# Will this change to a Trainium2 kernel pass its check?

The kernel runs 3 model parts in a row (gemma1b, dsv2, olmo1) on the 8 cores of one Trainium2 chip. It is written with Tile and Bass and kept as a source tree under src/, which a build step joins into one file. The check builds it, runs it in the instruction-level simulator with the race detector on, and compares the outputs with a reference. The source before the change passes.

## The change

~~~diff
--- a/src/common/exchange.py
+++ b/src/common/exchange.py
@@ -21,10 +21,10 @@
     phys = logical_to_physical_core_id(arm.logical - arm.logical % 8 + rank, arm.node_id_4)
     to = PhysicalAddress.from_phys(phys, node_id=arm.node_id_4)
     return to.pnc, to.rid, get_dma_mask_from_physical(int(arm) % 128, phys)
-def to_rank0(tc, every, mine):
+def to_rank0(tc, every, mine, stream):
     nc = tc.nc
     nc.sync.dma_start(every[0], mine)
-    with tc.collective(replica_groups=CHIP, shared_outs=[every[:]], sems=1, stream="rows") as cc:
+    with tc.collective(replica_groups=CHIP, shared_outs=[every[:]], sems=1, stream=stream) as cc:
         (arrived,) = cc.sems
         for arm in tc.SwitchCoreId(engines=[mybir.EngineType.Pool], n=128):
             rank = arm.logical % 8
--- a/src/common/stream.py
+++ b/src/common/stream.py
@@ -22,8 +22,8 @@
     def run(self, batches):
         for loads in batches:
             self.batch(*loads)
-def columns(tensor, source, count, dst=None):
+def pieces(tensor, source, cuts, dst=None):
     dst = tensor[:] if dst is None else dst
-    step = source.shape[2] // count
-    return [(tensor, source[:, :, at : at + step], dst[:, :, at : at + step]) for at in range(0, source.shape[2], step)]
+    edges = [0, *cuts, source.shape[1]]
+    return [(tensor, source[:, a:z, :], dst[:, a:z, :]) for a, z in zip(edges, edges[1:])]
 
--- a/src/dsv2/ffn.py
+++ b/src/dsv2/ffn.py
@@ -25,9 +25,9 @@
 def first(env, m):
     nc, b = env.nc, env.banks
     with env.lanes.section("dsv2.ffn", [m.hall2, m.gate, m.up, m.down, m.act, m.hida, m.hidb, m.parta, *b[:7]]) as s:
-        nc.gpsimd.memset(m.hida[:, 5, :], 0.0)
-        clear = s.pool.up(nc.gpsimd.memset(m.hidb[:, 5, :], 0.0))
-        nc.vector.wait_ge(s.pool.sem, clear)
+        nc.vector.memset(m.hida[:, 5, :], 0.0)
+        clear = s.dve.up(nc.vector.memset(m.hidb[:, 5, :], 0.0))
+        nc.vector.wait_ge(s.dve.sem, clear)
         ready = _lift(nc, s, m, b[0:3], TILES_ROWS, m.hida, 0, FIRST, env.stream.tick)
         nc.scalar.preload_act_table_set(LOG_EXP)
         _lower(nc, s, m, b[3:7], range(TILES), m.hida, m.parta, ready, 8 * FIRST)
--- a/src/dsv2/layer.py
+++ b/src/dsv2/layer.py
@@ -1,8 +1,8 @@
-from src.common.stream import columns
+from src.common.stream import pieces
 def rows(env, name):
     return env.ins["dsv2_" + name].rearrange("(k p) n -> p k n", p=128)
 def attention_loads(env, m):
-    return [[(w, rows(env, name))] for w, name in ((m.wkv, "w_kv"), (m.wq, "w_q"), (m.lift, "w_lift"), (m.wo, "w_o"))]
+    return {name: [(w, rows(env, name))] for w, name in ((m.wkv, "w_kv"), (m.wq, "w_q"), (m.lift, "w_lift"), (m.wo, "w_o"))}
 def pack(env, m):
     nc = env.nc
     with env.lanes.section("dsv2.pack", [m.wq, m.wkv, m.wqr, m.wkr]) as s:
@@ -12,10 +12,8 @@
         s.pool.up(nc.gpsimd.tensor_copy(m.wqr[:].rearrange("p k (h e) -> p k h e", h=2), q))
 def lift_loads(env, m):
     body = lambda t: t[:, : 16 * 684].rearrange("p (k n) -> p k n", k=16)
-    return [[(m.gate, rows(env, "w_gate"), body(m.gate))], columns(m.up, rows(env, "w_up"), 2, body(m.up))]
+    return [*pieces(m.gate, rows(env, "w_gate"), (4, 8, 12), body(m.gate)), (m.up, rows(env, "w_up"), body(m.up))]
 def lower_loads(env, m):
     down = env.ins["dsv2_w_down"]
-    body = down[:640, :].rearrange("(k p) n -> p k n", p=128)
-    parts = [*columns(m.down, body, 4, m.down[:, :5, :]), (m.down, down[640:, :], m.down[:44, 5, :])]
-    return [parts[:2], parts[2:]]
+    return [(m.down, down[:640, :].rearrange("(k p) n -> p k n", p=128), m.down[:, :5, :]), (m.down, down[640:, :], m.down[:44, 5, :])]
 
--- a/src/dsv2/output.py
+++ b/src/dsv2/output.py
@@ -7,6 +7,6 @@
     with lanes.section("dsv2.rows", [m.y1t, c.ident, m.nat, b[4], b[5]]) as s:
         leave.rows(nc, s, b[4:6], c.ident, lambda k: m.y1t[:, k, :], OWN, TILES, m.nat)
     every = nc.dram_tensor("y1_all", [8, OWN, WIDTH], BF16)
-    to_rank0(tc, every, m.nat[:OWN, :])
+    to_rank0(tc, every, m.nat[:OWN, :], "y1")
     return every, lambda: nc.sync.dma_start(out.rearrange("(j c) d -> c j d", c=8), every[:, :, :])
 
--- a/src/dsv2/plan.py
+++ b/src/dsv2/plan.py
@@ -37,7 +37,7 @@
     "hall2": (A + 3328, [128, 8, 16, 32], BF16),
     "act": (A + 34560, [128, 3, 208], F32),
     "hida": (A + 19744, [128, 6, 48], BF16),
-    "hidb": (A + 20736, [128, 6, 208], BF16),
+    "hidb": (A, [128, 6, 208], BF16),
     "parta": (A + 23232, [128, 8, 16, 6], BF16),
     "sumsa": (A + 24768, [128, 8, 16, 6], BF16),
     "partb": (A + 37920, [128, 8, 16, 26], BF16),
--- a/src/gemma1b/layer.py
+++ b/src/gemma1b/layer.py
@@ -1,12 +1,10 @@
-from src.common.stream import columns
 from src.gemma1b.config import HIDDEN_TILES
 def rows(env, name):
     return env.ins["gemma1b_" + name].rearrange("(k p) n -> p k n", p=128)
 def attention_loads(env, m):
     return [[(w, rows(env, name))] for w, name in ((m.wk, "w_k"), (m.wv, "w_v"), (m.wq, "w_q"), (m.wo, "w_o"))]
 def lift_loads(env, m):
-    up = columns(m.up, rows(env, "w_up"), 2)
-    return [[(m.gate, rows(env, "w_gate"))], [up[0]], [up[1]]]
+    return [[(m.gate, rows(env, "w_gate"))], [(m.up, rows(env, "w_up"))]]
 def lower_loads(env, m):
     down = env.ins["gemma1b_w_down"]
     full = len(HIDDEN_TILES) - 1
--- a/src/gemma1b/output.py
+++ b/src/gemma1b/output.py
@@ -2,11 +2,12 @@
 from src.common.arena import BF16
 from src.common.exchange import to_rank0
 from src.gemma1b.config import OWN, TILES, WIDTH
-def run(env, m, out):
-    tc, nc, lanes, c, b = env.tc, env.nc, env.lanes, env.c, env.banks
-    with lanes.section("gemma.rows", [c.y0t, c.ident, m.nat, b[4], b[5]]) as s:
-        leave.rows(nc, s, b[4:6], c.ident, lambda k: c.y0t[:, k, :], OWN, TILES, m.nat)
-    every = nc.dram_tensor("y0_all", [8, OWN, WIDTH], BF16)
-    to_rank0(tc, every, m.nat[:OWN, :])
-    return lambda: nc.sync.dma_start(out.rearrange("(j c) d -> c j d", c=8), every[:, :, :])
+def rows(env, m):
+    c, b = env.c, env.banks
+    with env.lanes.section("gemma.rows", [c.y0t, c.ident, m.nat, b[4], b[5]]) as s:
+        leave.rows(env.nc, s, b[4:6], c.ident, lambda k: c.y0t[:, k, :], OWN, TILES, m.nat)
+def send(env, m, out):
+    every = env.nc.dram_tensor("y0_all", [8, OWN, WIDTH], BF16)
+    to_rank0(env.tc, every, m.nat[:OWN, :], "y0")
+    return lambda: env.nc.sync.dma_start(out.rearrange("(j c) d -> c j d", c=8), every[:, :, :])
 
--- a/src/gemma1b/queries.py
+++ b/src/gemma1b/queries.py
@@ -9,6 +9,8 @@
         for part in range(2):
             for k in range(TILES):
                 last = nc.tensor.matmul(b[5 + part][:, :Q], m.wq[:, k, 128 * part : 128 * part + 128], m.hq[:, :, k, :], start=k == 0, stop=k == TILES - 1)
+                if part + k == 0:
+                    env.stream.tick()
             ready.append(s.pe.up(last))
         lo, hi = b[5][:, :Q], b[6][:, :Q]
         view = lambda ap: ap.rearrange("p (c t) -> p c t", c=8)
--- a/src/olmo1/layer.py
+++ b/src/olmo1/layer.py
@@ -1,11 +1,11 @@
 def loads(env, m):
     rows = lambda name: env.ins["olmo1_" + name].rearrange("(k p) n -> p k n", p=128)
     cache = lambda name: env.ins["olmo1_" + name].rearrange("b h s e -> s (b h) e")
-    wo = rows("w_o")
-    return [[load] for load in (
-        (m.k, cache("k_past")),
-        (m.wq, rows("w_q")), (m.wk, rows("w_k")), (m.wv, rows("w_v")),
-        (m.v, cache("v_past")),
-        (m.wo0, wo[:, 0:8, :]), (m.wo1, wo[:, 8:16, :]),
-    )]
+    k, wo = cache("k_past"), rows("w_o")
+    return {
+        "k0": [(m.k, k[:, :48, :], m.k[:, :48, :])], "k1": [(m.k, k[:, 48:, :], m.k[:, 48:, :])],
+        "qkv": [(m.wq, rows("w_q")), (m.wk, rows("w_k")), (m.wv, rows("w_v"))],
+        "v": [(m.v, cache("v_past"))],
+        "wo": [(m.wo0, wo[:, 0:8, :]), (m.wo1, wo[:, 8:16, :])],
+    }
 
--- a/src/schedule.py
+++ b/src/schedule.py
@@ -41,24 +41,26 @@
     o = env.arena.lay("olmo", o_plan.TABLE)
     t = setup.place(nc, env.arena)
     with tc.manual_schedule():
-        gemma_attention(env, g, t)
-        more = gemma_ffn(env, g, d)
-        dsv2_attention(env, d, g, more)
-        store0 = dsv2_out(env, d, g, o, outs)
+        gemma_attention(env, g, d, t)
+        gemma_ffn(env, g, d)
+        dsv2_attention(env, d, g)
+        dsv2_out(env, d, g, o)
         d_ffn.first(env, d)
         env.stream.gate()
-        env.stream.run(o_layer.loads(env, o)[2:])
-        y1, store1 = tail(env, d, o, outs)
+        more = o_layer.loads(env, o)
+        env.stream.batch(*more["k1"])
+        env.stream.batch(*more["qkv"])
+        store0, y1, store1 = tail(env, g, d, o, outs, more)
         o_output.clear(env, o)
         on_rank0(tc, lambda: (store0(), o_output.residual(env, o, y1), store1()))
         o_output.finish(env, o, outs[2])
-def gemma_attention(env, g, t):
-    nc, tc = env.nc, env.tc
+def gemma_attention(env, g, d, t):
+    nc, tc, stream = env.nc, env.tc, env.stream
     setup.load_first(nc, env.ins, env.c, t)
     pid = nc.sync.partition_id()
     g_entry.load(nc, env.ins, g, pid)
     setup.load_own(nc, env.ins, env.c, t, pid)
-    env.stream.run(g_layer.attention_loads(env, g))
+    stream.run(g_layer.attention_loads(env, g))
     nc.scalar.preload_act_table_set(LOG_EXP)
     with Round(tc, [g.hq[:], g.kvall[:], g.ysums[:], g.hall[:]]) as r:
         setup.fill_first(nc, env.lanes, env.arena, env.c, t)
@@ -69,27 +71,31 @@
         setup.load_rest(nc, env.ins, env.c, t)
         setup.mask(nc, env.lanes, env.c, t)
         g_queries.run(env, g)
-        env.stream.gate()
-        env.stream.run(g_layer.lift_loads(env, g))
+        stream.gate()
+        stream.run(g_layer.lift_loads(env, g))
         g_scores.run(env, g)
         g_mix.run(env, g)
         r.scatter(2, g.yhead[:])
         g_attn_out.run(env, g)
-        env.stream.gate()
-        env.stream.run(g_layer.lower_loads(env, g))
+        stream.gate()
+        more = d_layer.attention_loads(env, d)
+        stream.batch(*more["w_o"], *more["w_lift"])
         r.gather(3, g.h2[:])
         setup.fill_rest(nc, env.lanes, env.arena, env.c, t)
 def gemma_ffn(env, g, d):
+    stream = env.stream
     g_ffn.lift(env, g)
-    env.stream.gate()
-    env.stream.run(d_layer.attention_loads(env, d))
+    stream.gate()
+    stream.run(g_layer.lower_loads(env, g))
+    more = d_layer.attention_loads(env, d)
+    stream.batch(*more["w_kv"])
+    stream.batch(*more["w_q"])
     d_ffn.prepare(env, d)
-    first, *more = d_layer.lift_loads(env, d)
-    env.stream.batch(*first)
+    stream.batch(d_layer.lift_loads(env, d)[0])
     g_ffn.lower(env, g)
-    return more
-def dsv2_attention(env, d, g, more):
-    nc, tc = env.nc, env.tc
+def dsv2_attention(env, d, g):
+    nc, tc, stream = env.nc, env.tc, env.stream
+    more = d_layer.lift_loads(env, d)
     with Round(tc, [g.sumsa[:], d.hall[:], d.latall[:]]) as r:
         r.scatter(0, g.parta[:])
         d_layer.pack(env, d)
@@ -97,8 +103,8 @@
         g_ffn.lift_piece(env, g, 0, 4)
         nc.scalar.preload_act_table_set(LOG_EXP)
         g_fold.run(env, g, second=False)
-        env.stream.gate()
-        env.stream.run(more)
+        stream.gate()
+        stream.batch(*more[1:3])
         d_entry.run(env, d)
         r.gather(1, d.h[:])
         d_latent.run(env, d)
@@ -107,26 +113,25 @@
         g_ffn.lift_piece(env, g, 4, 7)
         nc.scalar.preload_act_table_set(LOG_EXP)
         d_queries.run(env, d)
-        env.stream.gate()
+        stream.gate()
+        stream.batch(*more[3:])
         d_ffn.prepare_lower(env, d)
-        env.stream.run(d_layer.lower_loads(env, d))
+        stream.batch(*d_layer.lower_loads(env, d))
         d_keys.run(env, d)
     d_scores.run(env, d)
     d_mix.run(env, d)
-def dsv2_out(env, d, g, o, outs):
+def dsv2_out(env, d, g, o):
     with Round(env.tc, [d.sums[:], d.hall2[:], g.sumsb[:]]) as r:
         r.scatter(0, d.part[:])
-        env.stream.run(o_layer.loads(env, o)[:1])
         g_ffn.lower_piece(env, g, 0, 9)
         r.scatter(2, g.partb[:])
         d_attn_out.run(env, d)
         env.stream.gate()
-        env.stream.run(o_layer.loads(env, o)[1:2])
+        env.stream.batch(*o_layer.loads(env, o)["k0"])
         r.gather(1, d.h[:])
         o_cache.run(env, o, 0, 48)
         g_fold.run(env, g, second=True)
-    return g_output.run(env, g, outs[0])
-def tail(env, d, o, outs):
+def tail(env, g, d, o, outs, more):
     nc, tc = env.nc, env.tc
     with Round(tc, [d.sumsa[:], o.hall[:], o.mixall[:], d.sumsb[:]]) as r:
         r.scatter(0, d.parta[:])
@@ -134,8 +139,12 @@
         d_ffn.lift_piece(env, d, 0, 2)
         nc.scalar.preload_act_table_set(LOG_EXP)
         d_fold.run(env, d, second=False)
+        env.stream.gate()
+        env.stream.batch(*more["v"])
+        env.stream.batch(*more["wo"])
         o_entry.run(env, o, d.y1t)
         r.gather(1, o.h[:])
+        g_output.rows(env, g)
         nc.scalar.preload_act_table_set(SILU)
         d_ffn.lift_piece(env, d, 2, 6)
         nc.scalar.preload_act_table_set(LOG_EXP)
@@ -148,5 +157,6 @@
         r.gather(2, o.mix[:])
         d_fold.run(env, d, second=True)
         o_output.project(env, o)
-    return d_output.run(env, d, outs[1])
+    store0 = g_output.send(env, g, outs[0])
+    return store0, *d_output.run(env, d, outs[1])
 
~~~

## Review

The diff reorders stream batches, moves hidb to offset A, and splits g_output. This look asks how src/schedule.py orders sections, gates and rounds before the change.

~~~text
$ cat -n src/schedule.py | sed -n '1,80p'
1	import src.dsv2.attn_out as d_attn_out
2	import src.dsv2.entry as d_entry
3	import src.dsv2.ffn as d_ffn
4	import src.dsv2.fold as d_fold
5	import src.dsv2.keys as d_keys
6	import src.dsv2.latent as d_latent
7	import src.dsv2.layer as d_layer
8	import src.dsv2.mix as d_mix
9	import src.dsv2.output as d_output
10	import src.dsv2.plan as d_plan
11	import src.dsv2.queries as d_queries
12	import src.dsv2.scores as d_scores
13	import src.gemma1b.attn_out as g_attn_out
14	import src.gemma1b.entry as g_entry
15	import src.gemma1b.ffn as g_ffn
16	import src.gemma1b.fold as g_fold
17	import src.gemma1b.keys as g_keys
18	import src.gemma1b.layer as g_layer
19	import src.gemma1b.mix as g_mix
20	import src.gemma1b.output as g_output
21	import src.gemma1b.plan as g_plan
22	import src.gemma1b.queries as g_queries
23	import src.gemma1b.scores as g_scores
24	import src.olmo1.cache as o_cache
25	import src.olmo1.entry as o_entry
26	import src.olmo1.layer as o_layer
27	import src.olmo1.mix as o_mix
28	import src.olmo1.output as o_output
29	import src.olmo1.plan as o_plan
30	import src.olmo1.scores as o_scores
31	import src.olmo1.token as o_token
32	from src.common import setup
33	from src.common.consts import GELU, LOG_EXP, SILU
34	from src.common.env import Env
35	from src.common.exchange import Round, on_rank0
36	def run(tc, ins, outs, stack):
37	    nc = tc.nc
38	    env = Env(tc, ins, stack)
39	    g = env.arena.lay("gemma", g_plan.TABLE)
40	    d = env.arena.lay("dsv2", d_plan.TABLE)
41	    o = env.arena.lay("olmo", o_plan.TABLE)
42	    t = setup.place(nc, env.arena)
43	    with tc.manual_schedule():
44	        gemma_attention(env, g, t)
45	        more = gemma_ffn(env, g, d)
46	        dsv2_attention(env, d, g, more)
47	        store0 = dsv2_out(env, d, g, o, outs)
48	        d_ffn.first(env, d)
49	        env.stream.gate()
50	        env.stream.run(o_layer.loads(env, o)[2:])
51	        y1, store1 = tail(env, d, o, outs)
52	        o_output.clear(env, o)
53	        on_rank0(tc, lambda: (store0(), o_output.residual(env, o, y1), store1()))
54	        o_output.finish(env, o, outs[2])
55	def gemma_attention(env, g, t):
56	    nc, tc = env.nc, env.tc
57	    setup.load_first(nc, env.ins, env.c, t)
58	    pid = nc.sync.partition_id()
59	    g_entry.load(nc, env.ins, g, pid)
60	    setup.load_own(nc, env.ins, env.c, t, pid)
61	    env.stream.run(g_layer.attention_loads(env, g))
62	    nc.scalar.preload_act_table_set(LOG_EXP)
63	    with Round(tc, [g.hq[:], g.kvall[:], g.ysums[:], g.hall[:]]) as r:
64	        setup.fill_first(nc, env.lanes, env.arena, env.c, t)
65	        g_entry.run(env, g)
66	        r.scatter(0, g.hmine[:])
67	        g_keys.run(env, g)
68	        r.gather(1, g.kvo[:])
69	        setup.load_rest(nc, env.ins, env.c, t)
70	        setup.mask(nc, env.lanes, env.c, t)
71	        g_queries.run(env, g)
72	        env.stream.gate()
73	        env.stream.run(g_layer.lift_loads(env, g))
74	        g_scores.run(env, g)
75	        g_mix.run(env, g)
76	        r.scatter(2, g.yhead[:])
77	        g_attn_out.run(env, g)
78	        env.stream.gate()
79	        env.stream.run(g_layer.lower_loads(env, g))
80	        r.gather(3, g.h2[:])
~~~

Lines 36 to 80 show the old order through most of the Gemma attention round; gates stand at lines 49, 72 and 78, and none before the attention loads of line 61. This look asks how the rest of src/schedule.py runs, in particular dsv2_attention, dsv2_out and tail.

~~~text
$ cat -n src/schedule.py | sed -n '80,155p'
80	        r.gather(3, g.h2[:])
81	        setup.fill_rest(nc, env.lanes, env.arena, env.c, t)
82	def gemma_ffn(env, g, d):
83	    g_ffn.lift(env, g)
84	    env.stream.gate()
85	    env.stream.run(d_layer.attention_loads(env, d))
86	    d_ffn.prepare(env, d)
87	    first, *more = d_layer.lift_loads(env, d)
88	    env.stream.batch(*first)
89	    g_ffn.lower(env, g)
90	    return more
91	def dsv2_attention(env, d, g, more):
92	    nc, tc = env.nc, env.tc
93	    with Round(tc, [g.sumsa[:], d.hall[:], d.latall[:]]) as r:
94	        r.scatter(0, g.parta[:])
95	        d_layer.pack(env, d)
96	        nc.scalar.preload_act_table_set(GELU)
97	        g_ffn.lift_piece(env, g, 0, 4)
98	        nc.scalar.preload_act_table_set(LOG_EXP)
99	        g_fold.run(env, g, second=False)
100	        env.stream.gate()
101	        env.stream.run(more)
102	        d_entry.run(env, d)
103	        r.gather(1, d.h[:])
104	        d_latent.run(env, d)
105	        r.gather(2, d.lat[:])
106	        nc.scalar.preload_act_table_set(GELU)
107	        g_ffn.lift_piece(env, g, 4, 7)
108	        nc.scalar.preload_act_table_set(LOG_EXP)
109	        d_queries.run(env, d)
110	        env.stream.gate()
111	        d_ffn.prepare_lower(env, d)
112	        env.stream.run(d_layer.lower_loads(env, d))
113	        d_keys.run(env, d)
114	    d_scores.run(env, d)
115	    d_mix.run(env, d)
116	def dsv2_out(env, d, g, o, outs):
117	    with Round(env.tc, [d.sums[:], d.hall2[:], g.sumsb[:]]) as r:
118	        r.scatter(0, d.part[:])
119	        env.stream.run(o_layer.loads(env, o)[:1])
120	        g_ffn.lower_piece(env, g, 0, 9)
121	        r.scatter(2, g.partb[:])
122	        d_attn_out.run(env, d)
123	        env.stream.gate()
124	        env.stream.run(o_layer.loads(env, o)[1:2])
125	        r.gather(1, d.h[:])
126	        o_cache.run(env, o, 0, 48)
127	        g_fold.run(env, g, second=True)
128	    return g_output.run(env, g, outs[0])
129	def tail(env, d, o, outs):
130	    nc, tc = env.nc, env.tc
131	    with Round(tc, [d.sumsa[:], o.hall[:], o.mixall[:], d.sumsb[:]]) as r:
132	        r.scatter(0, d.parta[:])
133	        nc.scalar.preload_act_table_set(SILU)
134	        d_ffn.lift_piece(env, d, 0, 2)
135	        nc.scalar.preload_act_table_set(LOG_EXP)
136	        d_fold.run(env, d, second=False)
137	        o_entry.run(env, o, d.y1t)
138	        r.gather(1, o.h[:])
139	        nc.scalar.preload_act_table_set(SILU)
140	        d_ffn.lift_piece(env, d, 2, 6)
141	        nc.scalar.preload_act_table_set(LOG_EXP)
142	        o_token.run(env, o)
143	        o_cache.run(env, o, 48, 96)
144	        d_ffn.lower_piece(env, d, 0, 16)
145	        r.scatter(3, d.partb[:])
146	        o_scores.run(env, o)
147	        o_mix.run(env, o)
148	        r.gather(2, o.mix[:])
149	        d_fold.run(env, d, second=True)
150	        o_output.project(env, o)
151	    return d_output.run(env, d, outs[1])
~~~

The diff moves hidb of src/dsv2/plan.py from A + 20736 to A. This look asks what the whole table places at A and who else lies in those bytes.

~~~text
$ cat -n src/dsv2/plan.py | sed -n '1,60p'
1	from src.common.arena import BF16, F32, WEIGHT as W, WORK as A
2	TABLE = {
3	    "wkv": (W + 69312, [128, 16, 576], BF16),
4	    "wq": (W + 87744, [128, 16, 384], BF16),
5	    "wqr": (W + 100032, [128, 16, 128], BF16),
6	    "lift": (W + 104128, [128, 4, 512], BF16),
7	    "wo": (W + 108224, [128, 2, 2048], BF16),
8	    "gate": (W + 116416, [128, 11040], BF16),
9	    "up": (W, [128, 11040], BF16),
10	    "down": (W + 22080, [128, 6, 2048], BF16),
11	    "wkr": (A + 25152, [128, 16, 128], BF16),
12	    "hall": (W + 138496, [128, 8, 16, 32], BF16),
13	    "xg": (A + 13280, [128, 16, 32], F32),
14	    "sq": (A + 15328, [128, 16, 32], BF16),
15	    "lv": (A + 13280, [128, 4, 256], BF16),
16	    "h": (A + 16352, [128, 16, 32], BF16),
17	    "rs": (A + 17376, [128, 32], F32),
18	    "lat": (A + 17504, [128, 5, 32], BF16),
19	    "latg": (A + 17824, [128, 4, 32], F32),
20	    "lsq": (A + 18336, [128, 4, 32], BF16),
21	    "lrs": (A + 18592, [128, 32], F32),
22	    "mix": (A + 18720, [128, 2, 256], BF16),
23	    "latall": (A + 29920, [128, 8, 5, 32], BF16),
24	    "q": (A + 32480, [128, 3, 256], BF16),
25	    "kn": (A + 34016, [128, 2, 256], BF16),
26	    "kr": (A + 35040, [128, 2, 256], BF16),
27	    "v": (A + 36064, [128, 2, 256], BF16),
28	    "t": (A + 47008, [128, 2, 256], F32),
29	    "sm": (W + 146688, [128, 4, 256], F32),
30	    "st": (A + 53888, [128, 16], F32),
31	    "p": (W + 138496, [128, 4, 256], F32),
32	    "pn": (W + 142592, [128, 4, 256], BF16),
33	    "pt": (W + 144640, [128, 2, 2, 256], BF16),
34	    "part": (A + 37088, [128, 8, 16, 32], BF16),
35	    "sums": (A + 22848, [128, 8, 16, 32], BF16),
36	    "x1": (A + 32480, [128, 16, 32], F32),
37	    "hall2": (A + 3328, [128, 8, 16, 32], BF16),
38	    "act": (A + 34560, [128, 3, 208], F32),
39	    "hida": (A + 19744, [128, 6, 48], BF16),
40	    "hidb": (A + 20736, [128, 6, 208], BF16),
41	    "parta": (A + 23232, [128, 8, 16, 6], BF16),
42	    "sumsa": (A + 24768, [128, 8, 16, 6], BF16),
43	    "partb": (A + 37920, [128, 8, 16, 26], BF16),
44	    "sumsb": (A + 44576, [128, 8, 16, 26], BF16),
45	    "y1t": (A + 51232, [128, 16, 32], BF16),
46	    "nat": (A + 26304, [128, 2048], BF16),
47	}
~~~

The change puts hidb at A to A + 2496 (6 x 208 x 2 bytes), below hall2 at A + 3328. The dsv2 table places no other tile below A + 3328. The diff changes the first function of src/dsv2/ffn.py from pool memsets to vector memsets. This look asks how hida, hidb, gate, up, down are used there and where ticks are made.

~~~text
$ cat -n src/dsv2/ffn.py | sed -n '1,80p'
1	from src.common import ffn
2	from src.common.consts import ACT, LOG_EXP
3	from src.dsv2.config import FIRST, HIDDEN_ROWS, OWN, TILES
4	TILES_ROWS = list(enumerate(HIDDEN_ROWS))
5	def prepare(env, m):
6	    for t in (m.gate, m.up):
7	        env.nc.gpsimd.memset(t[:, 16 * 684 :], 0.0)
8	def prepare_lower(env, m):
9	    env.nc.gpsimd.memset(m.down[:, 5, :], 0.0)
10	def _lift(nc, s, m, banks, tiles, hid, a, z, tick=None):
11	    return ffn.lift(
12	        nc, s, banks, tiles, TILES,
13	        lambda i, k: m.gate[:, 684 * k + 128 * i : 684 * k + 128 * i + 128],
14	        lambda i, k: m.up[:, 684 * k + 128 * i : 684 * k + 128 * i + 128],
15	        lambda k: m.hall2[:, :, k, a:z],
16	        ACT.Silu, lambda i: m.act[:, i, :], lambda i: hid[: HIDDEN_ROWS[i], i, :], 8 * (z - a), tick,
17	    )
18	def _lower(nc, s, m, banks, outs, hid, part, ready, columns):
19	    ffn.lower(
20	        nc, s, banks, outs, 6,
21	        lambda n, k: m.down[:, k, 128 * n : 128 * n + 128],
22	        lambda k: hid[:, k, :], ready,
23	        lambda n: part[:, :, n, :], columns, lambda bank: bank.rearrange("p (c t) -> p c t", c=8),
24	    )
25	def first(env, m):
26	    nc, b = env.nc, env.banks
27	    with env.lanes.section("dsv2.ffn", [m.hall2, m.gate, m.up, m.down, m.act, m.hida, m.hidb, m.parta, *b[:7]]) as s:
28	        nc.gpsimd.memset(m.hida[:, 5, :], 0.0)
29	        clear = s.pool.up(nc.gpsimd.memset(m.hidb[:, 5, :], 0.0))
30	        nc.vector.wait_ge(s.pool.sem, clear)
31	        ready = _lift(nc, s, m, b[0:3], TILES_ROWS, m.hida, 0, FIRST, env.stream.tick)
32	        nc.scalar.preload_act_table_set(LOG_EXP)
33	        _lower(nc, s, m, b[3:7], range(TILES), m.hida, m.parta, ready, 8 * FIRST)
34	def lift_piece(env, m, first, last):
35	    nc, b = env.nc, env.banks
36	    with env.lanes.section("dsv2.lift", [m.hall2, m.gate, m.up, m.act, m.hidb, *b[5 : 5 + min(3, last - first)]]) as s:
37	        _lift(nc, s, m, b[5:8], TILES_ROWS[first:last], m.hidb, FIRST, OWN)
38	def lower_piece(env, m, first, last):
39	    nc, b = env.nc, env.banks
40	    with env.lanes.section("dsv2.lower", [m.hidb, m.down, m.partb, *b[5 : 5 + min(3, last - first)]]) as s:
41	        _lower(nc, s, m, b[5:8], range(first, last), m.hidb, m.partb, (), 8 * (OWN - FIRST))
~~~

The diff gives to_rank0 a stream name in place of the fixed name rows. This look asks what Round, on_rank0 and to_rank0 do with semaphores, streams and queues.

~~~text
$ cat -n src/common/exchange.py | sed -n '1,80p'
1	from concourse import mybir
2	from concourse.libnrt import get_dma_mask_from_physical, logical_to_physical_core_id, PhysicalAddress
3	CHIP = [list(range(8))]
4	class Round:
5	    def __init__(self, tc, into):
6	        self.tc, self.into = tc, into
7	    def __enter__(self):
8	        self.ctx = self.tc.collective(replica_groups=CHIP, shared_outs=self.into, sems=len(self.into))
9	        self.cc = self.ctx.__enter__()
10	        return self
11	    def __exit__(self, *exc):
12	        return self.ctx.__exit__(*exc)
13	    def _send(self, i, mine, **how):
14	        count = self.cc.remote_dma_broadcast_einops(self.into[i], mine, remote_sem=self.cc.sems[i], **how)
15	        self.cc.wait_inc(self.cc.sems[i], count, acquire=[self.into[i]])
16	    def gather(self, i, mine, pattern="R p n t -> S p R n t"):
17	        self._send(i, mine, repeat=pattern)
18	    def scatter(self, i, mine, pattern="R p S n t -> S p R n t"):
19	        self._send(i, mine, rearrange=pattern)
20	def _route(arm, rank):
21	    phys = logical_to_physical_core_id(arm.logical - arm.logical % 8 + rank, arm.node_id_4)
22	    to = PhysicalAddress.from_phys(phys, node_id=arm.node_id_4)
23	    return to.pnc, to.rid, get_dma_mask_from_physical(int(arm) % 128, phys)
24	def to_rank0(tc, every, mine):
25	    nc = tc.nc
26	    nc.sync.dma_start(every[0], mine)
27	    with tc.collective(replica_groups=CHIP, shared_outs=[every[:]], sems=1, stream="rows") as cc:
28	        (arrived,) = cc.sems
29	        for arm in tc.SwitchCoreId(engines=[mybir.EngineType.Pool], n=128):
30	            rank = arm.logical % 8
31	            if rank:
32	                pid, rid, mask = _route(arm, 0)
33	                cc.remote_dma(every[rank], mine, remote_sem=arrived, pid=pid, routing_id=rid, dma_engine_mask=mask)
34	            else:
35	                cc.wait_entry_barrier(synchronizes=[every[:]])
36	                phys = [logical_to_physical_core_id(arm.logical + r, arm.node_id_4) for r in range(8)]
37	                total = sum(get_dma_mask_from_physical(p, phys[0]).bit_count() for p in phys[1:])
38	                cc.wait_inc(arrived, total, acquire=[every[:]])
39	def on_rank0(tc, body):
40	    for arm in tc.SwitchCoreId(engines=[mybir.EngineType.SP], n=128):
41	        if arm.logical % 8 == 0:
42	            body()
~~~

src/schedule.py lays the Gemma table of src/gemma1b/plan.py in the same arena as the dsv2 table. This look asks where partb, sumsb and nat of the Gemma table lie.

~~~text
$ cat -n src/gemma1b/plan.py | sed -n '40,52p'
40	    "act": (A, [128, 3, 256], F32),
41	    "hida": (A + 3072, [128, 7, 256], BF16),
42	    "hidb": (A + 52096, [128, 7, 128], BF16),
43	    "parta": (A + 6912, [128, 8, 9, 32], BF16),
44	    "partb": (A, [128, 8, 9, 16], BF16),
45	    "sumsa": (A + 20544, [128, 8, 9, 32], BF16),
46	    "sumsb": (A + 49792, [128, 8, 9, 16], BF16),
47	    "fold": (A + 11520, [128, 9, 32], F32),
48	    "fsq": (A + 12672, [128, 9, 32], BF16),
49	    "nat": (A + 47008, [128, 1152], BF16),
50	}
~~~

Gemma act lies at A to A + 3072, over the new hidb. Gemma nat spans A + 47008 to A + 49312 (1152 x 2 bytes); dsv2 sumsb spans A + 44576 to A + 51232 (8 x 16 x 26 x 2), so they overlap, and the change writes nat inside the Round that takes sumsb. The overlap of nat and sumsb is the main open point; rows writes nat before scatter 3 and send reads it after the Round. Gemma nat is a tile of the section gemma.rows and the source that Gemma's output hands to to_rank0. This look asks where src/ names nat, sumsb, hidb, y0t and y1t, to fix the readers and writers.

~~~text
$ grep -rnE '\.nat\b|sumsb|y0t|hidb|def rows|y1t' src
src/gemma1b/output.py:7:    with lanes.section("gemma.rows", [c.y0t, c.ident, m.nat, b[4], b[5]]) as s:
src/gemma1b/output.py:8:        leave.rows(nc, s, b[4:6], c.ident, lambda k: c.y0t[:, k, :], OWN, TILES, m.nat)
src/gemma1b/output.py:10:    to_rank0(tc, every, m.nat[:OWN, :])
src/gemma1b/layer.py:3:def rows(env, name):
src/gemma1b/plan.py:42:    "hidb": (A + 52096, [128, 7, 128], BF16),
src/gemma1b/plan.py:46:    "sumsb": (A + 49792, [128, 8, 9, 16], BF16),
src/gemma1b/fold.py:8:    sums = m.sumsb if second else m.sumsa
src/gemma1b/fold.py:9:    uses = [sums, m.fold, m.fsq, m.rs, m.x1, c.y0t, c.ident, c.ones, c.gain, c.eps, b[7], b[6]]
src/gemma1b/fold.py:26:        dve.up(nc.vector.tensor_tensor(c.y0t[:, :, a:z], yg, m.x1[:, :, a:z], ALU.add))
src/gemma1b/ffn.py:33:    with lanes.section("gemma.lift", [m.hall, m.gate, m.up, m.act, m.hidb, *b[: min(3, last - first)]]) as s:
src/gemma1b/ffn.py:34:        _lift(nc, s, m, b[0:3], TILES_ROWS[first:last], m.hidb, FIRST, OWN)
src/gemma1b/ffn.py:37:    with lanes.section("gemma.lower", [m.hidb, m.down, m.partb, *b[3 : 3 + min(3, last - first)]]) as s:
src/gemma1b/ffn.py:38:        _lower(nc, s, m, b[3:6], range(first, last), m.hidb, m.partb, (), 8 * (OWN - FIRST))
src/schedule.py:117:    with Round(env.tc, [d.sums[:], d.hall2[:], g.sumsb[:]]) as r:
src/schedule.py:131:    with Round(tc, [d.sumsa[:], o.hall[:], o.mixall[:], d.sumsb[:]]) as r:
src/schedule.py:137:        o_entry.run(env, o, d.y1t)
src/common/consts.py:32:    "y0t": (CONST + 6528, [128, 9, 48], BF16),
src/common/leave.py:2:def rows(nc, s, banks, ident, src, tokens, tiles, out, first=()):
src/common/softmax.py:3:def rows(nc, s, bank, mask, masked, p, normed, st, ready, scale=1.0):
src/dsv2/output.py:7:    with lanes.section("dsv2.rows", [m.y1t, c.ident, m.nat, b[4], b[5]]) as s:
src/dsv2/output.py:8:        leave.rows(nc, s, b[4:6], c.ident, lambda k: m.y1t[:, k, :], OWN, TILES, m.nat)
src/dsv2/output.py:10:    to_rank0(tc, every, m.nat[:OWN, :])
src/dsv2/layer.py:2:def rows(env, name):
src/dsv2/plan.py:40:    "hidb": (A + 20736, [128, 6, 208], BF16),
src/dsv2/plan.py:44:    "sumsb": (A + 44576, [128, 8, 16, 26], BF16),
src/dsv2/plan.py:45:    "y1t": (A + 51232, [128, 16, 32], BF16),
src/dsv2/fold.py:8:    sums = m.sumsb if second else m.sumsa
src/dsv2/fold.py:9:    with lanes.section("dsv2.fold", [sums, m.x1, m.y1t, c.ident, b[7]]) as s:
src/dsv2/fold.py:13:        s.dve.up(nc.vector.tensor_tensor(m.y1t[:, :, a:z], y, m.x1[:, :, a:z], ALU.add))
src/dsv2/ffn.py:27:    with env.lanes.section("dsv2.ffn", [m.hall2, m.gate, m.up, m.down, m.act, m.hida, m.hidb, m.parta, *b[:7]]) as s:
src/dsv2/ffn.py:29:        clear = s.pool.up(nc.gpsimd.memset(m.hidb[:, 5, :], 0.0))
src/dsv2/ffn.py:36:    with env.lanes.section("dsv2.lift", [m.hall2, m.gate, m.up, m.act, m.hidb, *b[5 : 5 + min(3, last - first)]]) as s:
src/dsv2/ffn.py:37:        _lift(nc, s, m, b[5:8], TILES_ROWS[first:last], m.hidb, FIRST, OWN)
src/dsv2/ffn.py:40:    with env.lanes.section("dsv2.lower", [m.hidb, m.down, m.partb, *b[5 : 5 + min(3, last - first)]]) as s:
src/dsv2/ffn.py:41:        _lower(nc, s, m, b[5:8], range(first, last), m.hidb, m.partb, (), 8 * (OWN - FIRST))
src/dsv2/attn_out.py:6:    uses = [m.sums, m.x1, m.sq, m.xg, m.rs, m.h, c.y0t, c.ident, c.ones, c.gain, c.eps, b[6], b[7]]
src/dsv2/attn_out.py:11:        x = c.y0t[:, :, :OWN]
src/dsv2/entry.py:6:    with lanes.section("dsv2.entry", [c.y0t, m.sq, m.xg, m.rs, m.h, c.ones, c.gain, c.eps, b[7]]) as s:
src/dsv2/entry.py:9:        x = c.y0t[:, :, :OWN]
~~~

Section gemma.rows writes nat; send, which reads it, stands after scatter 3 into sumsb. This look asks which check speaks of overwritten, stale or raced bytes.

~~~text
$ grep -rnE 'now another|another tensor|overwritten by|clobber|stale read|race detect|RaceDetect|race_detector|uninitialized read|unwritten' lib/concourse
(library or docs, not printed)
~~~

The race detector exists in race_detector.pyi line 112. This look asks which engines write nat in leave.rows and on what they wait.

~~~text
$ cat -n src/common/leave.py | sed -n '1,40p'
1	from src.common.arena import half
2	def rows(nc, s, banks, ident, src, tokens, tiles, out, first=()):
3	    pe, act, dve = s.pe, s.act, s.dve
4	    for line, count in first:
5	        nc.tensor.wait_ge(line.sem, count)
6	    for g, at in enumerate(range(0, tiles, 8)):
7	        n = min(8, tiles - at)
8	        for k in range(n):
9	            last = nc.tensor.transpose(half(banks[g])[:tokens, 128 * k : 128 * k + 128], src(at + k), ident[:, :])
10	        full = pe.up(last)
11	        dst, got = out[:tokens, 128 * at : 128 * (at + n)], half(banks[g])[:tokens, : 128 * n]
12	        if g % 2:
13	            nc.vector.wait_ge(pe.sem, full)
14	            dve.up(nc.vector.tensor_copy(dst, got))
15	        else:
16	            nc.scalar.wait_ge(pe.sem, full)
17	            act.up(nc.scalar.copy(dst, got))
~~~

Scalar and vector copies (leave.py lines 14 and 17) fill nat. Whether a peer must hear from this core after nat is filled turns on the sections before scatter 3; this look asks what src/common/ffn.py orders in the lift and lower between nat and partb.

~~~text
$ cat -n src/common/ffn.py | sed -n '1,70p'
1	from src.common.consts import ALU
2	def lift(nc, s, banks, tiles, depth, gate, up, moving, act_fn, act, hidden, columns, tick=None):
3	    pe, sc, dve = s.pe, s.act, s.dve
4	    ring, counts = len(banks), []
5	    for i, (m, rows) in enumerate(tiles):
6	        bank = banks[i % ring]
7	        if i >= ring:
8	            nc.tensor.wait_ge(dve.sem, counts[i - ring])
9	        for at, w in ((0, gate), (256, up)):
10	            for k in range(depth):
11	                last = nc.tensor.matmul(bank[: w(m, k).shape[-1], at : at + columns], w(m, k), moving(k), start=k == 0, stop=k == depth - 1)
12	                if tick and i + at + k == 0:
13	                    tick()
14	        full = pe.up(last)
15	        nc.scalar.wait_ge(pe.sem, full)
16	        if i >= ring:
17	            nc.scalar.wait_ge(dve.sem, counts[i - ring])
18	        lit = sc.up(nc.scalar.activation(act(i % ring)[:rows, :columns], bank[:rows, :columns], act_fn))
19	        nc.vector.wait_ge(sc.sem, lit)
20	        counts.append(dve.up(nc.vector.tensor_tensor(hidden(m), act(i % ring)[:rows, :columns], bank[:rows, 256 : 256 + columns], ALU.mult)))
21	    return counts
22	def lower(nc, s, banks, outs, depth, down, hidden, ready, out, columns, view):
23	    pe, sc, dve = s.pe, s.act, s.dve
24	    ring, freed = len(banks), []
25	    for i, n in enumerate(outs):
26	        bank = banks[i % ring]
27	        if i >= ring:
28	            line, count = freed[i - ring]
29	            nc.tensor.wait_ge(line.sem, count)
30	        for k in range(depth):
31	            if i == 0 and ready:
32	                nc.tensor.wait_ge(dve.sem, ready[k])
33	            last = nc.tensor.matmul(bank[:, :columns], down(n, k), hidden(k), start=k == 0, stop=k == depth - 1)
34	        full = pe.up(last)
35	        if i % 2:
36	            nc.vector.wait_ge(pe.sem, full)
37	            freed.append((dve, dve.up(nc.vector.tensor_copy(out(n), view(bank[:, :columns])))))
38	        else:
39	            nc.scalar.wait_ge(pe.sem, full)
40	            freed.append((sc, sc.up(nc.scalar.copy(out(n), view(bank[:, :columns])))))
41	def fold(nc, pe, ident, bank, parts, columns, tick=None):
42	    for r in range(8):
43	        last = nc.tensor.matmul(bank[:, :columns], ident[:, :], parts(r), start=r == 0, stop=r == 7)
44	        if tick and r == 0:
45	            tick()
46	    return pe.up(last)
~~~

Order on the peers could also come from o_token, which stands before scatter 3; this look asks which tiles src/olmo1/token.py reads and whether any comes from a peer after nat.

~~~text
$ cat -n src/olmo1/token.py | sed -n '1,60p'
1	from src.common.consts import ALU
2	from src.olmo1.config import HEADS, PAIRS, SEQS, TILES
3	def run(env, m):
4	    nc, lanes, c, b = env.nc, env.lanes, env.c, env.banks
5	    uses = [m.hall, m.wq, m.wk, m.wv, m.qk, m.turned, m.qr, m.vt, m.prod, c.turn64, c.gain, c.ones32, *b[:4]]
6	    with lanes.section("olmo.token", uses) as s:
7	        pe, act, dve = s.pe, s.act, s.dve
8	        for i, w in enumerate((m.wq, m.wk, m.wv)):
9	            bank = b[0] if i < 2 else b[1]
10	            for h in range(HEADS):
11	                at = PAIRS * (i % 2) + SEQS * h
12	                for k in range(TILES):
13	                    last = nc.tensor.matmul(bank[:, at : at + SEQS], w[:, k, 128 * h : 128 * h + 128], m.hall[:, :, k, :], start=k == 0, stop=k == TILES - 1)
14	            if i:
15	                full = pe.up(last)
16	            if i == 1:
17	                nc.scalar.wait_ge(pe.sem, full)
18	                qk = act.up(nc.scalar.copy(m.qk[:], b[0][:, : 2 * PAIRS]))
19	        nc.tensor.wait_ge(act.sem, qk)
20	        swapped = pe.up(nc.tensor.matmul(b[2][:, : 2 * PAIRS], c.turn64[:, :], m.qk[:, :], start=True, stop=True))
21	        nc.scalar.wait_ge(pe.sem, full)
22	        act.up(nc.scalar.copy(m.vt[:], b[1][:, :PAIRS]))
23	        nc.vector.wait_ge(pe.sem, swapped)
24	        t = dve.up(nc.vector.tensor_scalar(m.turned[:], b[2][:, : 2 * PAIRS], c.gain[:, 93:94], None, ALU.mult))
25	        nc.vector.wait_ge(act.sem, qk)
26	        nc.vector.wait_ge(dve.sem, t)
27	        t = dve.up(nc.vector.scalar_tensor_tensor(m.qr[:], b[0][:, : 2 * PAIRS], c.gain[:, 92:93], m.turned[:], ALU.mult, ALU.add))
28	        nc.vector.wait_ge(dve.sem, t)
29	        t = dve.up(nc.vector.tensor_tensor(m.prod[:], m.qr[:, :PAIRS], m.qr[:, PAIRS:], ALU.mult))
30	        nc.tensor.wait_ge(dve.sem, t)
31	        pe.up(nc.tensor.matmul(b[3][:PAIRS, 0:1], m.prod[:, :], c.ones32[:, :], start=True, stop=True))
~~~

o_token waits for hall, filled by gather 1, which stands ahead of gemma.rows; lift and lower name no peer signal sent after nat. This look asks how the simulator feeds remote DMA writes into the detector, in order to decide whether nat against sumsb is reported as a race.

~~~text
$ grep -rnE 'on_remote_dma_received|RemoteDmaReceived|remote.*race|race.*remote' lib/concourse
(library or docs, not printed)
~~~

bass_interp.py lines 2932 to 2933 pass a remote-arrival record of a batch to the core's detector, where the core has one. Nat against sumsb weighs most.

## Verdict

1. The change moves gemma.rows, the writer of Gemma nat, from before the tail Round into it, behind r.gather(1, o.h), and sends nat after the Round.
2. Gemma nat lies at A + 47008 and is 1152 x 2 = 2304 bytes, to A + 49312. dsv2 sumsb lies at A + 44576 and is 8 x 16 x 26 x 2 = 6656 bytes, to A + 51232. The tables share all of nat. Before, nat was filled and handed to to_rank0 ahead of the Round's entry barrier.
3. Now scalar and vector copies (leave.py lines 14 and 17) fill nat after that barrier. A peer's scatter 3 of partb writes the same bytes. The peer waits for hall in o_token, which comes from gather 1, ahead of gemma.rows; lift and lower carry no signal sent after nat. No read line orders the copies against the peer's write.
4. Later, send would also read sumsb bytes as nat; the race likely comes first, since scatter 3 stands ahead of send.
5. hidb at A to A + 2496 ends below hall2 at A + 3328; Gemma partb at A to A + 2304 is sent before first, and Tile's ordering of that source was not read.
6. Open: the two streams of to_rank0.

Forecast: data race.

## The check

~~~text
tile_stack_gemma1b_dsv2_olmo1.py: 49 modules, 1504 lines
E   concourse.bass_interp.WorkerRaceCondition: Worker process crashed during simulation: 1 (exit code 1), 2 (exit code 1), 3 (exit code 1), 4 (exit code 1), 5 (exit code 1), 6 (exit code 1), 7 (exit code 1), 8 (exit code 1)
E   Worker 1 raised bass_rust.RaceCondition: Multi-core race on timed_kernel/dsv2_sumsb_200: prior op issued by core 0, current op issued by core 3 (detected on core 0)
E   WRITE(timed_kernel/dsv2_sumsb_200) without proper synchronization with prior op WRITE(timed_kernel/gemma_nat_158) which is core 0 Activation instruction #123, but this WRITE is only synchronized with core 0 Activation instructions through #122.
E   Prior Instruction I-2465 : ACT TensorCopy wait:S[lane_pe1]>=52 out=[dt.bfloat16@timed_kernel/gemma_nat_158_set:[[1152, 48], [1, 1024]]] in=[dt.bfloat16@bank4_set:[[1024, 48], [1, 1024]]]  update:S[lane_act1]++1 layer=timed_kernel
E   Current Instruction I-2956 :  PL RemoteDMABroadcastHostgenTriggerAnt wait:S[lane_pe0]>=42 out=[dt.bfloat16@timed_kernel/dsv2_sumsb_200_set:[[3328, 128], [1, 3328]]] in=[dt.bfloat16@timed_kernel/dsv2_partb_199_set:[[3328, 128], [1, 3328]]] contiguous_bytes=832 remote_sem=131 remote_sem_name=collective_5_88 local_sem_update=SyncUpdate(sync_type='semaphore', id=134, ant_name='DMAHOSTGEN0_88', update_mode='sem-add-imm', update_value=16, update_reg=None) src_stride_d=832 src_stride_i=262144 src_stride_j=0 dst_stride_s=832 dst_stride_i=262144 dst_stride_j=0 dim_i=128 dim_j=1 dst_shared=False cce=0 cce_dtype=0 replica_group_size=8 port_peer_only=False  layer=timed_kernel
E   Prior WRITE AP: PhysicalAccessPattern(ap=[[1152, 48], [1, 1024]], offset=0, dtype=dt.bfloat16, dynamic_ap_info=None, memref='timed_kernel/gemma_nat_158', memsetref='timed_kernel/gemma_nat_158_set', shape_register=None, bass_ap=None)
E   Current WRITE AP: PhysicalAccessPattern(ap=[[3328, 128], [1, 416]], offset=1248, dtype=dt.bfloat16, dynamic_ap_info=None, memref='timed_kernel/dsv2_sumsb_200', memsetref='timed_kernel/dsv2_sumsb_200_set', shape_register=None, bass_ap=None)
E   Shadow view of prior WRITE:1666
E   Shadow view of current WRITE:1687
E   Prior Instruction Traceback:
E     File "test_sim_stack_gemma1b_dsv2_olmo1.py", line 1161, in test_tile_stack_gemma1b_dsv2_olmo1
E       _rtest()
E     File "test_sim_stack_gemma1b_dsv2_olmo1.py", line 867, in test_tile_stack_gemma1b_dsv2_olmo1
E       _ret = tile_stack_gemma1b_dsv2_olmo1_kernel(tc, ins, outs)
E     File "src/main.py:17, in tile_stack_gemma1b_dsv2_olmo1_kernel
E       schedule__run(tc, {name: ap for name, ap in ins.items()}, outs, stack)
E     File "src/schedule.py:53, in schedule__run
E       store0, y1, store1 = schedule__tail(env, g, d, o, outs, more)
E     File "src/schedule.py:147, in schedule__tail
E       gemma1b_output__rows(env, g)
E     File "src/gemma1b/output.py:8, in gemma1b_output__rows
E       common_leave__rows(env.nc, s, b[4:6], c.ident, lambda k: c.y0t[:, k, :], gemma1b_config__OWN, gemma1b_config__TILES, m.nat)
E     File "src/common/leave.py:17, in common_leave__rows
E       act.up(nc.scalar.copy(dst, got))
E   Current Instruction Traceback:
E     File "test_sim_stack_gemma1b_dsv2_olmo1.py", line 1161, in test_tile_stack_gemma1b_dsv2_olmo1
E       _rtest()
E     File "test_sim_stack_gemma1b_dsv2_olmo1.py", line 867, in test_tile_stack_gemma1b_dsv2_olmo1
E       _ret = tile_stack_gemma1b_dsv2_olmo1_kernel(tc, ins, outs)
E     File "src/main.py:17, in tile_stack_gemma1b_dsv2_olmo1_kernel
E       schedule__run(tc, {name: ap for name, ap in ins.items()}, outs, stack)
E     File "src/schedule.py:53, in schedule__run
E       store0, y1, store1 = schedule__tail(env, g, d, o, outs, more)
E     File "src/schedule.py:154, in schedule__tail
E       r.scatter(3, d.partb[:])
E     File "src/common/exchange.py:19, in scatter
E       self._send(i, mine, rearrange=pattern)
E     File "src/common/exchange.py:14, in _send
E       count = self.cc.remote_dma_broadcast_einops(self.into[i], mine, remote_sem=self.cc.sems[i], **how)
E     File "concourse/tile.py", line 989, in remote_dma_broadcast_einops
E     File "concourse/bass.py", line 830, in remote_dma_broadcast_einops
E   (The other workers' errors are in this exception's `raised`, and on stderr.)
1 failed
~~~

## Finding the cause

The run reports the race between the Activation copy into gemma_nat and core 3's scatter of partb into dsv2_sumsb, as the lines say. With hidb moved, no dsv2 tile lies in its old range from A + 20736 up to A + 22848, where sums begins; the range ended at A + 23232. This look asks where the setup temporaries of TEMPS lie and whether they reach that range.

~~~text
$ cat -n src/common/setup.py | sed -n '1,75p'
1	import numpy as np
2	from concourse import bass, mybir
3	from src.common.arena import BF16, F32, WEIGHT, half
4	from src.common.consts import ALU, EPS, FAR, GAINS, LATER, ROWS
5	from src.common import tables
6	I32 = mybir.dt.int32
7	AT = WEIGHT + 138496
8	TEMPS = {
9	    "grow": (AT, [128, 128], BF16),
10	    "key1": (AT + 256, [128, 8, 48], I32),
11	    "late": (AT + 8448, [128, 2, 384], F32),
12	    "own": (AT + 3328, [128, 2, 128], BF16),
13	    "query": (AT + 7424, [128, 2, 2, 128], BF16),
14	    "turns": (AT + 3840, [128, 256], F32),
15	    "grow2": (AT + 4864, [128, 128], BF16),
16	    "key2": (AT + 5120, [128, 8, 32], I32),
17	    "cs2": (AT + 6144, [128, 2, 2, 32], BF16),
18	    "cs2r": (AT + 6400, [128, 2, 2, 4, 32], BF16),
19	}
20	def place(nc, arena):
21	    t = arena.lay("setup", TEMPS)
22	    t.tables = nc.inline_tensor(np.concatenate([tables.identity(), tables.quarter_turn(32), tables.quarter_turn(64)], axis=1), "tables32")
23	    t.where = nc.inline_tensor(tables.positions(), "positions32")
24	    return t
25	def load_first(nc, ins, c, t):
26	    nc.scalar.dma_start(c.ident32[:], t.tables[:, 0:128])
27	    for name, (first, rows, _, _) in GAINS.items():
28	        if first < LATER:
29	            nc.scalar.dma_start(t.grow[first : first + rows, :], ins[name].rearrange("(r d) -> r d", d=128))
30	def load_own(nc, ins, c, t, pid):
31	    for i, name in enumerate(("cos", "sin")):
32	        mine = ins["gemma1b_" + name].rearrange("(j c) d -> c j d", c=8)[bass.ds(pid, 1), :, :]
33	        nc.sync.dma_start(t.own[:48, i, :], mine.rearrange("o j d -> (o j) d"))
34	        tiles = ins["gemma1b_" + name].rearrange("(s k p) d -> s p k d", s=2, p=96)
35	        nc.sync.dma_start(t.query[:96, i, :, :], tiles[bass.ds(pid % 2, 1), :, :, :].rearrange("o p k d -> (o p) k d"))
36	    nc.sync.dma_start(c.pos[:, 2:6], t.where[:, bass.ds(pid * 4 + 2, 4)])
37	def load_rest(nc, ins, c, t):
38	    nc.gpsimd.iota(t.key1[:], [[1, 8], [8, 48]], base=0, channel_multiplier=0)
39	    nc.gpsimd.dma_start(t.turns[:], t.tables[:, 128:384])
40	    nc.gpsimd.dma_start(c.pos[:, 0:2], t.where[:, 0:2])
41	    for name, (first, rows, _, _) in GAINS.items():
42	        if first >= LATER:
43	            at = first - LATER
44	            nc.gpsimd.dma_start(t.grow2[at : at + rows, :], ins[name].rearrange("(r d) -> r d", d=128))
45	    for row, name in ((92, "olmo1_cos"), (93, "olmo1_sin")):
46	        for at in (0, 64):
47	            nc.gpsimd.dma_start(t.grow2[row - LATER : row - LATER + 1, at : at + 64], ins[name][:, :])
48	    for i, name in enumerate(("cos", "sin")):
49	        tiles = ins["dsv2_" + name].rearrange("(j q c) d -> c j q d", q=2, c=4)
50	        for k in range(4):
51	            nc.gpsimd.dma_start(t.cs2[32 * k : 32 * k + 32, i, :, :], tiles[k, :, :, :])
52	def gains(nc, dve, c, got, first, last):
53	    for at, count, added, factor in [*GAINS.values(), (92, 2, 0.0, 1.0)]:
54	        if first <= at < last:
55	            dve.up(nc.vector.tensor_scalar(c.gain[:, at : at + count], got[:, at - first : at - first + count], added, factor, ALU.add, ALU.mult))
56	def fill_first(nc, lanes, arena, c, t):
57	    b = arena.banks
58	    uses = [c.eps, c.ident, c.ones, c.ident32, c.gain, c.cos1, c.sin1, c.cosq, c.sinq, t.grow, t.own, t.query, b[0], b[2]]
59	    with lanes.section("setup", uses) as s:
60	        pe, act, dve = s.pe, s.act, s.dve
61	        nc.vector.memset(c.ones[:], 1.0)
62	        for i, value in enumerate(EPS):
63	            nc.vector.memset(c.eps[:, i : i + 1], value)
64	        ident = dve.up(nc.vector.tensor_copy(c.ident[:], c.ident32[:]))
65	        nc.tensor.wait_ge(dve.sem, ident)
66	        rows = pe.up(nc.tensor.transpose(half(b[0])[:, 0:LATER], t.grow[:LATER, :], c.ident[:LATER, :LATER]))
67	        for i in range(2):
68	            last = nc.tensor.transpose(half(b[2])[:, 64 * i : 64 * i + 48], t.own[:48, i, :], c.ident[:48, :48])
69	            for k in range(2):
70	                at = 128 + 192 * i + 96 * k
71	                last = nc.tensor.transpose(half(b[2])[:, at : at + 96], t.query[:96, i, k, :], c.ident[:96, :96])
72	        own = pe.up(last)
73	        nc.scalar.wait_ge(pe.sem, own)
74	        nc.scalar.copy(c.cos1[:], half(b[2])[:, 0:48])
75	        nc.scalar.copy(c.sin1[:], half(b[2])[:, 64:112])
~~~

Of the plan tables, src/dsv2/plan.py and lines 40 to 50 of src/gemma1b/plan.py were printed; this look asks which calls of arena.lay and raw SBUF placements the whole of src/ holds.

~~~text
$ grep -rnE 'alloc_sbuf|sbuf_tensor|\.lay\(|tile_pool|\.slab|arena\.base' src
src/schedule.py:39:    g = env.arena.lay("gemma", g_plan.TABLE)
src/schedule.py:40:    d = env.arena.lay("dsv2", d_plan.TABLE)
src/schedule.py:41:    o = env.arena.lay("olmo", o_plan.TABLE)
src/common/arena.py:9:        self.slab = stack.enter_context(nc.sbuf_tensor("arena", [128, END // 4], F32, align_bytes=64))
src/common/arena.py:19:            out[name] = self.nc.alloc_sbuf_tensor_at(f"{prefix}_{name}", shape, dtype, offset=self.base + at)
src/common/setup.py:21:    t = arena.lay("setup", TEMPS)
src/common/env.py:11:        self.c = self.arena.lay("const", consts.TABLE)
~~~

The temporaries of setup start at WEIGHT + 138496, and the grep shows four lay calls beyond setup's own, besides the slab and the placement in src/common/arena.py. From A + 20352 to A + 22656 no tile of the tail lies in the tables read. Does moving nat there end the race?

The detector names the Activation copy into gemma_nat (leave.py line 17) on core 0 and core 3's scatter of partb into dsv2_sumsb on core 0. The Gemma table holds nat at A + 47008 to A + 49312, inside dsv2 sumsb, A + 44576 to A + 51232. The change moved the copy from the end of dsv2_out, ahead of the tail Round, to inside that Round (g_output.rows, schedule.py line 147). The entry barrier no longer stands between the copy and a peer's scatter 3 (line 154), and send would read nat after the Round. The change took hidb out of A + 20736 to A + 23232 by moving it to A, but left nat in place. dsv2 hida ends at A + 19744 + 6 x 48 x 2 = A + 20320; sums begins at A + 22848.

~~~diff
--- a/src/gemma1b/plan.py
+++ b/src/gemma1b/plan.py
@@ -46,6 +46,6 @@
     "sumsb": (A + 49792, [128, 8, 9, 16], BF16),
     "fold": (A + 11520, [128, 9, 32], F32),
     "fsq": (A + 12672, [128, 9, 32], BF16),
-    "nat": (A + 47008, [128, 1152], BF16),
+    "nat": (A + 20352, [128, 1152], BF16),
 }
 
~~~

The reported race on sumsb likely disappears, since nat then ends at A + 22656 and shares no byte with a tile written later in the tail. The kernel likely passes; the split weight loads and the two streams of to_rank0 remain unproven.

~~~text
tile_stack_gemma1b_dsv2_olmo1.py: 49 modules, 1504 lines
Relative error of output 0 in the simulator: 5.047e-03
Relative error of output 1 in the simulator: 6.667e-03
Relative error of output 2 in the simulator: 7.557e-03
1 passed
~~~

## Why

The change moved the filling of Gemma's nat from the end of dsv2_out in src/schedule.py into the Round of tail, after r.gather(1, o.h[:]). nat spans A + 47008 to A + 49312, inside dsv2's sumsb, A + 44576 to A + 51232, which r.scatter(3, d.partb[:]) of the peers writes. The first run ended in a RaceCondition: core 3's write to sumsb on core 0 was not synchronized with core 0's Activation copy into nat (src/common/leave.py line 17). Moving nat alone to A + 20352 made the check pass, which bears out the shared bytes as the cause.

In these runs, nat on bytes of sumsb held when filled and handed to to_rank0 before the Round that receives sumsb, and failed when filled inside it; filled inside it, nat held on other bytes.

Read before the verdict: src/schedule.py:1-80, src/schedule.py:80-155, src/dsv2/plan.py:1-60, src/dsv2/ffn.py:1-80, src/common/exchange.py:1-80, src/gemma1b/plan.py:40-52, src/common/leave.py:1-40, src/common/ffn.py:1-70, src/olmo1/token.py:1-60.
